# Will this change to a Trainium2 kernel pass its check?

The kernel runs 3 model parts in a row (switch, bloom560, glmedge) on the 8 cores of one Trainium2 chip. It is written with Tile and Bass and kept as a source tree under src/, which a build step joins into one file. The check builds it, runs it in the instruction-level simulator with the race detector on, and compares the outputs with a reference. The source before the change passes.

## The change

~~~diff
--- a/src/bloom560/attention.py
+++ b/src/bloom560/attention.py
@@ -4,6 +4,7 @@
     order = [(0, range(0, 4)), (1, range(0, 4)), (0, range(4, 8)), (1, range(7, 3, -1))]
     units = [(h, i, 128 * i + 128) for h, tiles in order for i in tiles]
     on_dve = (1, 3, 5, 7, 9, 13)
+    fill = range(10, 16)
     def __init__(self, k, projections):
         super().__init__(k)
         a, self.projections = k.a, projections
--- a/src/common/exchange.py
+++ b/src/common/exchange.py
@@ -66,7 +66,8 @@
         pieces = lambda rows: rows.rearrange("r j f -> r (j f)").rearrange("r (c e) -> c r e", e=2048)
         sync = self.k.nc.sync
         if len(self.parts) > 1:
-            sync.dma_start(out=rows[:, 1:, :, :], in_=every[:, 1:, :, :])
+            out, in_ = (x.rearrange("b r j f -> (r j) b f") for x in (rows[:, 1:, :, :], every[:, 1:, :, :]))
+            sync.dma_start(out=out, in_=in_)
             return
         for b in range(4):
             sync.dma_start(out=pieces(rows[b, 1:, :, :]), in_=pieces(every[b, 1:, :, :]))
--- a/src/common/softmax.py
+++ b/src/common/softmax.py
@@ -14,6 +14,7 @@
 class Units:
     key = values = s = p = pt = nat = negm = rec = back = None
     units = on_dve = ()
+    fill = ()
     def __init__(self, k):
         self.k, self.t, self.last = k, {}, len(self.units) - 1
     def wait(self, engine, *key):
@@ -32,6 +33,8 @@
         if u >= 2:
             self.wait(nc.tensor, "max", u - 2)
         out = k.a.bank(2 * (u % 2), 2)
+        if u in self.fill:
+            warm(k, 2 * (u % 2), 1)
         for x in range(0, n, 512):
             last = nc.tensor.matmul(out[:, x : min(n, x + 512)], self.q(head, tile), self.key[:, x : min(n, x + 512)], start=True, stop=True)
         self.t["score", u] = k.pe, k.pe(last)
--- a/src/switch/sections.py
+++ b/src/switch/sections.py
@@ -96,19 +96,20 @@
         masked = route.masks(k)
         outproj.begin(k)
         touch(k, pe="wo1", act="sent", dve="h1", bank=6, spare=5)
+        counted = route.count(k, masked)
         outproj.project_own(k, 0)
-        counted = route.count(k, masked)
+        route.sender(k, counted)
         outproj.project_own(k, 1)
-        route.sender(k, counted)
+        route.gated(k)
+        ready = route.receiver(k)
         outproj.select(k, outproj.project_shared(k))
         finished(k, k.act, "sent")
         finished(k, k.dve, "sent")
-        warm(k, 6, 4)
+        warm(k, 6, 2)
         rows = columns.turn_rest(k, a.bank(7)[:, 420:])
+        route.turn(k, ready)
+        columns.copy_rest(k, a.bank(7)[:, 420:], rows)
         warm(k, 6, 6)
-        route.gated(k)
-        route.turn(k, route.receiver(k))
-        columns.copy_rest(k, a.bank(7)[:, 420:], rows)
 def expert(k):
     nc, a = k.nc, k.a
     with section(
@@ -119,7 +120,6 @@
         pool="hid1 alibi2",
     ):
         touch(k, pe="compact", act="hc relu1", dve="hid1", spare=5)
-        warm(k, 6, 2)
         tail = k.pool(nc.gpsimd.memset(a.hid1[:, :, experts.SLOTS :], 0.0))
         rest(k, "sent")
         got_down = load.load_expert(k, "down")
@@ -131,5 +131,5 @@
         for _ in aside:
             pass
         experts.expand(k, hid, experts.down(k, hid, tail, got_down))
-        warm(k, 2, 8)
+        warm(k, 2, 4)
 
~~~

## Review

The change reorders the route section of src/switch/sections.py, adds warm matmuls, and reshapes one DMA. Which sections and tile names does src/switch/sections.py hold up to line 80, before the change?

~~~text
$ cat -n src/switch/sections.py | sed -n '1,80p'
1	from itertools import chain
2	from src.bloom560 import load as bloom_load
3	from src.bloom560 import prepare
4	from src.common import columns, constants
5	from src.common.norm import LN_EXP
6	from src.common.order import finished, section
7	from src.common.stream import landed, rest
8	from src.common.warm import touch, warm
9	from src.switch import attention, experts, front, load, outproj, qkv, route
10	def attend(k):
11	    nc, a = k.nc, k.a
12	    with section(
13	        k, "switch_attention",
14	        pe="ps ident zeros six x1all h1t w_raw qa1 qb1 k1 p1 pt1 v1 nat1 flip",
15	        act="ps x1all junk_s r1 colv h1t qf1 k1 v1 s1 negm1 p1 pt1 mix1b",
16	        dve="ps counti row16 colv x1all junk_v r1 h1t side k1 qf1 qa1 qb1 bias_a bias_b s1 negm1 pt1 rec1 nat1 mix1b",
17	        pool=constants.ALL + " w_raw six wext2 v1 got1a wo1",
18	    ):
19	        got_s = columns.load_sixes(k)
20	        nc.scalar.preload_act_table_set(LN_EXP)
21	        first = constants.begin(k)
22	        k.pool.wait(nc.tensor, first)
23	        warm(k, 3, 12)
24	        got_i = k.load_index()
25	        got_x = front.load_x(k, 0, 2) | front.load_x(k, 2, 2)
26	        got_w = qkv.load_w(k, qkv.K)
27	        got_x |= front.load_x(k, 4, 4)
28	        got_w |= qkv.load_w(k, qkv.Q, qkv.V)
29	        k.pid, k.pid_sp = k.find(nc.vector, got_i), k.find(nc.sync, got_i)
30	        k.half, k.half_sp = k.pid % 2, k.pid_sp % 2
31	        got_w = qkv.own_first(k, got_w, k.find(nc.gpsimd, got_i) % 2)
32	        x = front.Tokens(k, got_x)
33	        for i in range(4):
34	            x.square(i)
35	            if i % 2:
36	                x.rstd(i // 2)
37	        nc.tensor.wait_ge(*got_s)
38	        sixes = columns.turn_sixes(k, a.bank(1))
39	        for i in range(4):
40	            x.scale(i)
41	            if i % 2:
42	                x.turn(i // 2)
43	        gain = columns.copy_sixes(k, a.bank(1), sixes)
44	        warm(k, 3, 5)
45	        got_b = load.load_bias(k)
46	        load.load_out_projection(k)
47	        load.load_own_tokens(k)
48	        route.load_gates(k)
49	        load.load_expert(k, "gate")
50	        columns.load_rest(k)
51	        load.load_expert(k, "up")
52	        for engine in (nc.scalar, nc.vector):
53	            k.dve.wait(engine, gain)
54	        for b in (1, 0, 2):
55	            x.out(0, b)
56	        k.pool.wait(nc.tensor, got_w[qkv.K])
57	        first_k = qkv.project(k, qkv.K, 0, x)
58	        k.pool.wait(nc.tensor, got_w[qkv.Q])
59	        first_q = qkv.project(k, qkv.Q, 0, x)
60	        for i in range(4, 8):
61	            x.square(i)
62	        x.rstd(2)
63	        x.rstd(3)
64	        for i in range(4, 8):
65	            x.scale(i)
66	            if i % 2:
67	                x.turn(i // 2)
68	        k.dve.wait(nc.gpsimd, k.dve.n)
69	        ones = k.pool(nc.gpsimd.memset(a.v1[:, :, :, 64:65], 1.0))
70	        late = constants.build(k)
71	        k.pool.wait(nc.gpsimd, k.pool(nc.gpsimd.memset(a.got1a[:], 0.0)))
72	        k.pool.wait(nc.gpsimd, k.pool(nc.gpsimd.memset(a.wo1[64:128, 4:8, :], 0.0)))
73	        prepare.zero(k)
74	        keys = [qkv.keys(k, 0, first_k, on_act=True)]
75	        queries = qkv.queries(k, 0, first_q, on_act=True)
76	        for b in range(3):
77	            x.out(1, b)
78	        second_k = qkv.project(k, qkv.K, 1, x)
79	        k.pool.wait(nc.vector, first)
80	        own = qkv.own(k, 0, queries)
~~~

Those lines showed the Switch attention section up to line 80, with the tile names per engine, but not the route section. In the rest of the file, which engine lists and order does the route section have, and what follows it?

~~~text
$ cat -n src/switch/sections.py | sed -n '80,140p'
80	        own = qkv.own(k, 0, queries)
81	        keys.append(qkv.keys(k, 1, second_k, on_act=True))
82	        for ticket in got_b:
83	            nc.vector.wait_ge(*ticket)
84	        k.pool.wait(nc.tensor, got_w[qkv.V])
85	        attention.Attention(k, x, ones, {0: [*keys, (k.dve, own)]}, late).run()
86	def dispatch(k):
87	    a = k.a
88	    with section(
89	        k, "switch_dispatch",
90	        pe="ps ident selg compact xo got1a got1b wo1 sel h1 zeros below mown owner mine ones split blocks nrowb six eight sloperow",
91	        act="ps zeros junk_s rr h1",
92	        dve="ps gown mown rank sel pos16 selg gall mall sums mine owner split nrow nrowb cnt row16 val compact count comb expand h1 rr colv ba2 bx2",
93	    ):
94	        rest(k, "mix1b")
95	        bloom_load.load_qkv(k)
96	        masked = route.masks(k)
97	        outproj.begin(k)
98	        touch(k, pe="wo1", act="sent", dve="h1", bank=6, spare=5)
99	        outproj.project_own(k, 0)
100	        counted = route.count(k, masked)
101	        outproj.project_own(k, 1)
102	        route.sender(k, counted)
103	        outproj.select(k, outproj.project_shared(k))
104	        finished(k, k.act, "sent")
105	        finished(k, k.dve, "sent")
106	        warm(k, 6, 4)
107	        rows = columns.turn_rest(k, a.bank(7)[:, 420:])
108	        warm(k, 6, 6)
109	        route.gated(k)
110	        route.turn(k, route.receiver(k))
111	        columns.copy_rest(k, a.bank(7)[:, 420:], rows)
112	def expert(k):
113	    nc, a = k.nc, k.a
114	    with section(
115	        k, "switch_experts",
116	        pe="ps sent_in compact hc w_e_gate w_e_up hid1 w_e_down expand eo zeros",
117	        act="ps zeros colv hc relu1 eo back wraw2 wqkv2",
118	        dve="ps colv cnt ncmax flag hc relu1 hid1 eo back alibi2 wqkv2 wext2",
119	        pool="hid1 alibi2",
120	    ):
121	        touch(k, pe="compact", act="hc relu1", dve="hid1", spare=5)
122	        warm(k, 6, 2)
123	        tail = k.pool(nc.gpsimd.memset(a.hid1[:, :, experts.SLOTS :], 0.0))
124	        rest(k, "sent")
125	        got_down = load.load_expert(k, "down")
126	        bloom_load.load_out_projection(k)
127	        bloom_load.load_up(k, (0, 1))
128	        ready = experts.compaction(k)
129	        aside = chain(prepare.alongside(k), route.overflow(k))
130	        hid = experts.gate_up(k, ready, aside)
131	        for _ in aside:
132	            pass
133	        experts.expand(k, hid, experts.down(k, hid, tail, got_down))
134	        warm(k, 2, 8)
~~~

The read printed switch_dispatch (lines 86 to 111); its count, sender, gated, receiver and turn live in the module route that line 9 imports. What do count, sender, gated, receiver and turn emit on each engine, and which banks do they use?

~~~text
$ cat -n src/switch/route.py | sed -n '1,80p'
1	import concourse.bass as bass
2	from src.common.arena import BF
3	from src.common.kernel import ALU, AX, src
4	from src.switch.config import SLOTS, WINDOW
5	def load_gates(k):
6	    g, st, a = k.ins["switch_gates"], k.stream, k.a
7	    st.load(a.gall, a.gall[:], g[:, :].rearrange("(p i) c -> p i c", i=8))
8	    st.load(a.gown, a.gown[:], src(g, k.pid_sp * 256, (2048, 4), (8, 32), (1, 8)))
9	def masks(k):
10	    a, v, dve = k.a, k.nc.vector, k.dve
11	    v.tensor_scalar(a.mown[:], a.gown[:], 0.0, None, op0=ALU.not_equal)
12	    dve.wait(v, dve(v.tensor_scalar(a.mall[:], a.gall[:], 0.0, None, op0=ALU.not_equal)))
13	    dve.wait(v, dve(v.tensor_reduce(a.sums[:], a.mall[:].rearrange("p i c -> p c i"), axis=AX.X, op=ALU.add)))
14	    v.tensor_copy(a.mine[:, 0:1], a.sums[:, bass.ds(k.pid, 1)])
15	    return dve(v.tensor_tensor(a.split[:], a.owner[:, :, 0:8], a.sums[:].unsqueeze(1).broadcast_to([128, 8, 8]), op=ALU.mult))
16	def count(k, masked):
17	    nc, a, ps = k.nc, k.a, k.a.bank(7)
18	    k.dve.wait(nc.tensor, masked)
19	    nc.tensor.matmul(ps[:, 0:8], a.below[:], a.mown[:], start=True, stop=True)
20	    nc.tensor.matmul(ps[:, 16:17], a.owner[:].rearrange("p d j -> p (d j)"), a.mine[:, 0:1], start=True, stop=True)
21	    return k.pe(nc.tensor.matmul(ps[0:1, 64:128], a.ones[:, 0:1], a.split[:].rearrange("p r c -> p (r c)"), start=True, stop=True))
22	def sender(k, counted):
23	    nc, a, v, dve, pe, ps = k.nc, k.a, k.nc.vector, k.dve, k.pe, k.a.bank(7)
24	    pe.wait(v, counted)
25	    dve(v.tensor_copy(a.nrowb[:, 0:1], ps[:, 16:17]))
26	    v.tensor_copy(a.nrow[:, 0:1], ps[:, 16:17])
27	    v.tensor_copy(a.cnt[0:1, :], ps[0:1, 64:128])
28	    ranks = dve(v.scalar_tensor_tensor(a.rank[:], ps[:, 0:8], 1.0, a.mown[:], op0=ALU.add, op1=ALU.mult))
29	    dve.wait(nc.tensor, ranks)
30	    before = pe(nc.tensor.matmul(ps[:, 17:18], a.blocks[:], a.nrowb[:, 0:1], start=True, stop=True))
31	    dve.wait(v, ranks)
32	    dve.wait(v, dve(v.tensor_scalar(a.rank[:], a.rank[:], -1.0, None, op0=ALU.add)))
33	    wide = lambda x: x.unsqueeze(2).broadcast_to([128, 8, 16])
34	    for h in range(2):
35	        sel, pos = a.sel[:, h, :].rearrange("p (c j) -> p c j", c=8), a.pos16[:, h, :].unsqueeze(1).broadcast_to([128, 8, 16])
36	        last = v.tensor_tensor(sel, wide(a.rank[:]), pos, op=ALU.is_equal)
37	    dve(last)
38	    pe.wait(v, before)
39	    dve(v.tensor_copy(a.nrow[:, 1:2], ps[:, 17:18]))
40	def gated(k):
41	    a, v = k.a, k.nc.vector
42	    for h in range(2):
43	        sel, selg = (x[:, h, :].rearrange("p (c j) -> p c j", c=8) for x in (a.sel, a.selg))
44	        last = v.tensor_tensor(selg, sel, a.gown[:].unsqueeze(2).broadcast_to([128, 8, 16]), op=ALU.mult)
45	    return k.dve(last)
46	def receiver(k):
47	    a, v, dve = k.a, k.nc.vector, k.dve
48	    dve.wait(v, dve.n)
49	    v.tensor_scalar(a.val[:, 0, :], a.row16[:], a.nrow[:, 0:1], None, op0=ALU.is_lt)
50	    dve.wait(v, dve(v.tensor_scalar(a.val[:, 1, :], a.row16[:], a.nrow[:, 1:2], 1.0, op0=ALU.add, op1=ALU.add)))
51	    dve.wait(v, dve(v.tensor_tensor(a.val[:, 0, :], a.val[:, 0, :], a.val[:, 1, :], op=ALU.mult)))
52	    dve.wait(v, dve(v.tensor_scalar(a.val[:, 0, :], a.val[:, 0, :], -1.0, None, op0=ALU.add)))
53	    v.tensor_scalar(a.compact[:, 0, :], a.count[:], a.val[:, 0, 0:1], None, op0=ALU.is_equal)
54	    return dve(v.tensor_scalar(a.compact[:, 1, :], a.count[:], a.val[:, 0, 1:2], None, op0=ALU.is_equal))
55	def overflow(k):
56	    a, v, dve = k.a, k.nc.vector, k.dve
57	    one = lambda i: a.ncmax[0:1, i : i + 1]
58	    dve.wait(v, dve.n)
59	    v.tensor_reduce(one(9), a.cnt[0:1, :], axis=AX.X, op=ALU.max)
60	    dve.wait(v, dve(v.tensor_reduce(a.ncmax[0:1, 0:8], a.cnt[0:1, :].rearrange("p (r c) -> p c r", c=8), axis=AX.X, op=ALU.add)))
61	    dve.wait(v, dve(v.tensor_reduce(one(8), a.ncmax[0:1, 0:8], axis=AX.X, op=ALU.max)))
62	    dve.wait(v, dve(v.tensor_scalar(one(8), one(8), float(SLOTS), None, op0=ALU.is_gt)))
63	    dve.wait(v, dve(v.tensor_scalar(one(9), one(9), float(WINDOW), None, op0=ALU.is_gt)))
64	    dve.wait(v, dve(v.tensor_tensor(one(10), one(8), one(9), op=ALU.max)))
65	    dve(v.tensor_copy(a.flag[0:1, 0:1], one(10)))
66	    yield
67	def turn(k, ready):
68	    nc, a, v = k.nc, k.a, k.nc.vector
69	    bank = a.bank(7, dtype=BF)
70	    k.dve.wait(nc.tensor, ready)
71	    for h in range(2):
72	        nc.tensor.transpose(bank[:, 128 * h : 128 * h + 128], a.selg[:, h, :], a.ident[:])
73	        for s in range(2):
74	            last = nc.tensor.transpose(bank[:, 256 + 256 * s + 128 * h : 384 + 256 * s + 128 * h], a.compact[:, h, 128 * s : 128 * s + 128], a.ident[:])
75	    k.pe.wait(v, k.pe(last))
76	    v.tensor_copy(a.comb[:].rearrange("p h t -> p (h t)"), bank[:, 0:256])
77	    k.dve(v.tensor_copy(a.expand[:].rearrange("p s h t -> p (s h t)"), bank[:, 256:768]))
~~~

The read printed route.py in full: turn writes bank 7 bf16 columns 0 to 768, count and sender use bank 7 fp32 columns up to 128, and receiver waits on dve.n. In outproj, which waits stand in select, and which banks do project_own and project_shared use?

~~~text
$ cat -n src/switch/outproj.py | sed -n '1,80p'
1	from src.common.arena import BF
2	from src.common.kernel import ACTF, ALU
3	from src.common.norm import mean_square
4	from src.common.warm import warm
5	from src.switch.config import D, EPS
6	WIDE = ((0, 512), (512, 768))
7	def begin(k):
8	    for lo, hi in WIDE:
9	        k.nc.tensor.matmul(k.a.ps[:, lo:hi], k.a.ident[:], k.a.xo[:, lo:hi], start=True, stop=False)
10	def project_own(k, i):
11	    lo, hi = WIDE[i]
12	    for r in range(8):
13	        k.nc.tensor.matmul(k.a.ps[:, lo:hi], k.a.got1a[:, r, :], k.a.wo1[:, r, lo:hi], start=False, stop=r == 7)
14	def project_shared(k):
15	    nc, a = k.nc, k.a
16	    ticks = []
17	    for lo, hi in WIDE:
18	        for r in range(8):
19	            rows = slice(64 * (r % 2), 64 * (r % 2) + 64)
20	            last = nc.tensor.matmul(a.ps[rows, lo:hi], a.got1b[64:128, r, :], a.wo1[64:128, r // 2, lo:hi], start=False, stop=r >= 6, skip_group_check=True)
21	        ticks.append(k.pe(last))
22	    return ticks
23	def select(k, ticks):
24	    nc, a, pe, act, dve = k.nc, k.a, k.pe, k.act, k.dve
25	    v, s = nc.vector, nc.scalar
26	    for i, (lo, hi) in enumerate(WIDE):
27	        pe.wait(s, ticks[i])
28	        squared = act(mean_square(nc, s, a.junk_s[:, lo:hi], a.ps[:, lo:hi], D, a.rr[:, i : i + 1]))
29	        if i == 0:
30	            act.wait(v, squared)
31	            first = dve(v.tensor_scalar(a.rr[:, 0:1], a.rr[:, 0:1], EPS, None, op0=ALU.add))
32	    act.wait(s, squared)
33	    dve.wait(s, first)
34	    act.wait(s, act(s.activation(a.rr[:, 1:2], a.rr[:, 1:2], ACTF.Ln, bias=a.rr[:, 0:1])))
35	    rstd = act(s.activation(a.rr[:, 0:1], a.rr[:, 1:2], ACTF.Exp, scale=-0.5))
36	    warm(k, 6, 4)
37	    act.wait(v, rstd)
38	    act.wait(s, rstd)
39	    wide = dve(v.tensor_scalar_mul(a.h1[:, 0:512], a.ps[:, 0:512], a.rr[:, 0:1]))
40	    act.wait(nc.tensor, act(s.activation(a.h1[:, 512:D], a.ps[:, 512:D], ACTF.Copy, scale=a.rr[:, 0:1])))
41	    for lo, hi in WIDE[::-1]:
42	        if lo == 0:
43	            dve.wait(nc.tensor, wide)
44	        for h, eng, c, copy in ((1, v, dve, v.tensor_copy), (0, s, act, s.copy)):
45	            rows = a.ps[:, 1024 * (h + 1) + lo : 1024 * (h + 1) + hi]
46	            pe.wait(eng, pe(nc.tensor.matmul(rows, a.sel[:, h, :], a.h1[:, lo:hi], start=True, stop=True)))
47	            c(copy(a.sent[:, h, lo:hi], rows))
~~~

The change adds a warm call in Units.score of src/common/softmax.py. In lines 1 to 80 of that file, what does score wait for before it writes the bank, and what order do units, banks and waits follow?

~~~text
$ cat -n src/common/softmax.py | sed -n '1,80p'
1	from src.common.arena import BF
2	from src.common.kernel import ACTF, ALU
3	from src.common.warm import warm
4	COLUMNS = (slice(0, 65), slice(65, 130))
5	def spread(half, i, n, turned):
6	    if n == 4:
7	        return [(half.rearrange("p s (b j) -> p b s j", b=2), turned.rearrange("p (b s j) -> p b s j", b=2, s=8))]
8	    pairs, at = [], 0
9	    while n:
10	        m, b, s = 2 - i % 2 if n > 1 else 1, i // 2, 4 * (i % 2)
11	        pairs.append((half[:, s : s + 4 * m, 32 * b : 32 * b + 32], turned[:, at : at + 128 * m].rearrange("p (s j) -> p s j", j=32)))
12	        i, n, at = i + m, n - m, at + 128 * m
13	    return pairs
14	class Units:
15	    key = values = s = p = pt = nat = negm = rec = back = None
16	    units = on_dve = ()
17	    def __init__(self, k):
18	        self.k, self.t, self.last = k, {}, len(self.units) - 1
19	    def wait(self, engine, *key):
20	        counter, tick = self.t[key]
21	        counter.wait(engine, tick)
22	    def place(self, u):
23	        return self.units[u][1] % 4
24	    def mixed(self, u):
25	        return (6 + u // 4 % 2 if u < self.last else 7 - u // 4 % 2), self.place(u)
26	    def halves(self, u):
27	        n = self.units[u][2] // 128
28	        mid = (n + 1) // 2 if u == self.last else n
29	        return [(i, lo, hi, bank) for i, lo, hi, bank in ((0, 0, mid, 4 + u % 2), (1, mid, n, 0)) if lo < hi]
30	    def score(self, u):
31	        k, nc, (head, tile, n) = self.k, self.k.nc, self.units[u]
32	        if u >= 2:
33	            self.wait(nc.tensor, "max", u - 2)
34	        out = k.a.bank(2 * (u % 2), 2)
35	        for x in range(0, n, 512):
36	            last = nc.tensor.matmul(out[:, x : min(n, x + 512)], self.q(head, tile), self.key[:, x : min(n, x + 512)], start=True, stop=True)
37	        self.t["score", u] = k.pe, k.pe(last)
38	    def maximum(self, u):
39	        k, v, (head, tile, n) = self.k, self.k.nc.vector, self.units[u]
40	        self.wait(v, "score", u)
41	        if u >= 2:
42	            self.wait(v, "exp", u - 2, 0)
43	        self.t["max", u] = k.dve, k.dve(v.tensor_tensor_reduce(
44	            out=self.s[:, u % 2, 0:n], in0=k.a.bank(2 * (u % 2), 2)[:, 0:n], in1=self.bias(head, tile, n), scale=-1.0, scalar=3.0e38,
45	            op0=ALU.add, op1=ALU.min, accum_out=self.negm[:, u : u + 1],
46	        ))
47	    def exp(self, u):
48	        k, s = self.k, self.k.nc.scalar
49	        self.wait(s, "max", u)
50	        if u >= 2:
51	            self.wait(s, "turn", u - 2, 0)
52	        for i, lo, hi, _ in self.halves(u):
53	            x = slice(128 * lo, 128 * hi)
54	            self.t["exp", u, i] = k.act, k.act(s.activation(self.p[:, u % 2, x], self.s[:, u % 2, x], ACTF.Exp, bias=self.negm[:, u : u + 1], scale=-1.0))
55	    def turn(self, u, only=slice(None)):
56	        k, nc = self.k, self.k.nc
57	        for i, lo, hi, bank in self.halves(u)[only]:
58	            self.wait(nc.tensor, "exp", u, i)
59	            if u >= 2:
60	                self.wait(nc.tensor, *(("max", u - 1) if i else ("copy", u - 2, 0)))
61	            for j in range(lo, hi):
62	                last = nc.tensor.transpose(k.a.bank(bank, dtype=BF)[:, 128 * (j - lo) : 128 * (j - lo) + 128], self.weights(self.p[:, u % 2, :], j), k.a.ident[:])
63	            self.t["turn", u, i] = k.pe, k.pe(last)
64	    def copy(self, u):
65	        k, nc = self.k, self.k.nc
66	        on_dve = u in self.on_dve or u == self.last
67	        eng, c, copy = (nc.vector, k.dve, nc.vector.tensor_copy) if on_dve else (nc.scalar, k.act, nc.scalar.copy)
68	        for i, lo, hi, bank in self.halves(u):
69	            self.wait(eng, "turn", u, i)
70	            if u >= 2 and not i:
71	                self.wait(eng, "mix", u - 2)
72	            self.t["copy", u, i] = c, c(copy(self.pt[:, u % 2, 128 * lo : 128 * hi], k.a.bank(bank, dtype=BF)[:, 0 : 128 * (hi - lo)]))
73	    def mix(self, u):
74	        k, nc, (bank, place), taken = self.k, self.k.nc, self.mixed(u), COLUMNS[self.units[u][0]]
75	        if u % 4 == 0 and u >= 8:
76	            self.wait(nc.tensor, "sent", u - 8)
77	        if u == self.last:
78	            self.wait(nc.tensor, "sent", u - 7)
79	        out, v, n = k.a.bank(bank)[:, 128 * place : 128 * place + 65], self.values[:].rearrange("p j h e -> p j (h e)"), self.units[u][2] // 128
80	        for i, lo, hi, _ in self.halves(u):
~~~

The softmax change calls warm, and the section change moves and shortens warm calls. In src/common/warm.py, what does warm write, which operands does it read, and what does touch do with its banks?

~~~text
$ cat -n src/common/warm.py | sed -n '1,60p'
1	from src.common.kernel import ACTF
2	def warm(k, bank, n):
3	    out = k.a.bank(bank) if isinstance(bank, int) else bank
4	    for _ in range(n):
5	        k.nc.tensor.matmul(out, k.a.zeros[:, 0:128], k.a.zeros[:], start=True, stop=True)
6	def touch(k, pe="", act="", dve="", bank=7, spare=6):
7	    nc, column = k.nc, k.a.first_column
8	    for name in pe.split():
9	        nc.tensor.matmul(k.a.bank(bank)[0:1, 0:1], column(name), k.a.zeros[:, 0:1], start=True, stop=True)
10	    for names, eng, c, row in ((act, nc.scalar, k.act, 0), (dve, nc.vector, k.dve, 32)):
11	        cells = [column(name) for name in names.split()] + [k.a.bank(spare)[row : row + 1, 0:1]]
12	        for cell in cells:
13	            rows = slice(0, 128) if cell.shape[0] == 128 else slice(row, row + 1)
14	            last = eng.activation(cell, k.a.zeros[rows, 0:1], ACTF.Copy) if eng is nc.scalar else eng.memset(cell, 0.0)
15	        c.wait(eng, c(last))
16	    return k.dve.n
~~~

Those files showed that warm reads zeros and writes a full bank, that score waits on max of u-2, and that select copies banks 2 to 5 into sent. Hazards so far: memory shared by selg, compact, val or sel with tiles still read when they are now written early; zeros in the bloom560 attention section. Which lines place the names in the arena?

~~~text
$ grep -rnE '\b(compact|selg|val|expand|comb)\b' src
src/bloom560/sections.py:15:        pe="ps comb back_in ident z2 zeros vrows vquads wraw2 ba2 wext2 bx2",
src/bloom560/sections.py:19:        touch(k, pe="comb", act="z2t", dve="y0b z2")
src/switch/experts.py:11:            last = chain(nc, outs[t], ((a.sent_in[:, h, t::KT], a.compact[:, h, 0:SLOTS]) for h in range(2)))
src/switch/experts.py:63:def expand(k, hid, done):
src/switch/experts.py:71:            last = chain(nc, out, ((a.expand[:, s, h, :], a.eo[:, s, lo:hi]) for s in range(2)))
src/switch/fallback.py:37:    nc.vector.memset(a.comb[:], 0.0)
src/switch/sections.py:90:        pe="ps ident selg compact xo got1a got1b wo1 sel h1 zeros below mown owner mine ones split blocks nrowb six eight sloperow",
src/switch/sections.py:92:        dve="ps gown mown rank sel pos16 selg gall mall sums mine owner split nrow nrowb cnt row16 val compact count comb expand h1 rr colv ba2 bx2",
src/switch/sections.py:116:        pe="ps sent_in compact hc w_e_gate w_e_up hid1 w_e_down expand eo zeros",
src/switch/sections.py:121:        touch(k, pe="compact", act="hc relu1", dve="hid1", spare=5)
src/switch/sections.py:133:        experts.expand(k, hid, experts.down(k, hid, tail, got_down))
src/switch/route.py:43:        sel, selg = (x[:, h, :].rearrange("p (c j) -> p c j", c=8) for x in (a.sel, a.selg))
src/switch/route.py:44:        last = v.tensor_tensor(selg, sel, a.gown[:].unsqueeze(2).broadcast_to([128, 8, 16]), op=ALU.mult)
src/switch/route.py:49:    v.tensor_scalar(a.val[:, 0, :], a.row16[:], a.nrow[:, 0:1], None, op0=ALU.is_lt)
src/switch/route.py:50:    dve.wait(v, dve(v.tensor_scalar(a.val[:, 1, :], a.row16[:], a.nrow[:, 1:2], 1.0, op0=ALU.add, op1=ALU.add)))
src/switch/route.py:51:    dve.wait(v, dve(v.tensor_tensor(a.val[:, 0, :], a.val[:, 0, :], a.val[:, 1, :], op=ALU.mult)))
src/switch/route.py:52:    dve.wait(v, dve(v.tensor_scalar(a.val[:, 0, :], a.val[:, 0, :], -1.0, None, op0=ALU.add)))
src/switch/route.py:53:    v.tensor_scalar(a.compact[:, 0, :], a.count[:], a.val[:, 0, 0:1], None, op0=ALU.is_equal)
src/switch/route.py:54:    return dve(v.tensor_scalar(a.compact[:, 1, :], a.count[:], a.val[:, 0, 1:2], None, op0=ALU.is_equal))
src/switch/route.py:72:        nc.tensor.transpose(bank[:, 128 * h : 128 * h + 128], a.selg[:, h, :], a.ident[:])
src/switch/route.py:74:            last = nc.tensor.transpose(bank[:, 256 + 256 * s + 128 * h : 384 + 256 * s + 128 * h], a.compact[:, h, 128 * s : 128 * s + 128], a.ident[:])
src/switch/route.py:76:    v.tensor_copy(a.comb[:].rearrange("p h t -> p (h t)"), bank[:, 0:256])
src/switch/route.py:77:    k.dve(v.tensor_copy(a.expand[:].rearrange("p s h t -> p (s h t)"), bank[:, 256:768]))
src/switch/plan.py:20:        ("sel", [2, 128], BF), ("comb", [2, 128], BF), ("compact", [2, 256], BF), ("expand", [2, 2, 128], BF),
src/switch/plan.py:46:    ("rank", [8], F32), ("val", [2, 2], F32), ("nrow", [2], F32), ("nrowb", [2], BF), ("cnt", [64], F32), ("selg", [2, 128], BF), ("ncmax", [12], F32), ("flag", [2], I32), end=WU2 + 65_536,
src/switch/combine.py:7:            last = nc.tensor.matmul(a.ps[:, lo:hi], a.comb[:, h, :], a.back_in[:, h, lo:hi], start=False, stop=h == 1, skip_group_check=True)
~~~

The grep pointed to src/switch/plan.py lines 20 and 46 for sel, comb, compact, expand, val and selg. Which tiles lie beside or over these?

~~~text
$ cat -n src/switch/plan.py | sed -n '1,75p'
1	from src.common.arena import A0, BF, F32, I32, W0, WU2, stack
2	from src.switch.config import SLOTS
3	E0 = W0
4	N0 = WU2 + 37_376
5	PLAN = {
6	    **stack(E0, ("w_e_gate", [6, 1536], BF), ("w_e_up", [6, 1536], BF), ("w_e_down", [12, 768], BF), end=WU2),
7	    **stack(N0, ("w_raw", [3, 6, 192], BF), ("six", [1032], BF), ("eight", [1024], BF), end=N0 + 11_520),
8	    **stack(N0 + 11_520, ("wo1", [8, 768], BF), end=WU2 + 65_536),
9	    **stack(WU2 + 28_672, ("xo", [768], BF)),
10	    **stack(WU2 + 30_720, ("bias_a", [1920], BF), ("bias_b", [1408], BF), end=N0),
11	    **stack(A0, ("x1all", [8, 768], BF), ("h1t", [6, 1024], BF)),
12	    **stack(A0, ("s1", [2, 1024], F32), ("p1", [2, 1024], BF), ("nat1", [4, 64], BF)),
13	    **stack(WU2 + 24_576, ("pt1", [2, 1024], BF)),
14	    **stack(A0 + 45_088, ("qf1", [1024], BF), end=A0 + 48_160),
15	    **stack(A0 + 24_576, ("qa1", [1024], BF), ("k1", [1024], BF), ("v1", [8, 2, 65], BF), ("qb1", [512], BF), ("mix1a", [8, 128], BF), ("got1a", [8, 128], BF)),
16	    **stack(A0 + 22_016, ("mix1b", [8, 64], BF)),
17	    **stack(A0 + 42_016, ("got1b", [8, 64], BF)),
18	    **stack(
19	        A0 + 35_872,
20	        ("sel", [2, 128], BF), ("comb", [2, 128], BF), ("compact", [2, 256], BF), ("expand", [2, 2, 128], BF),
21	        ("sent_in", [2, 768], BF), ("back_in", [2, 768], BF),
22	    ),
23	    **stack(WU2 + 21_504, ("junk_v", [768], BF), ("junk_s", [768], BF)),
24	    **stack(
25	        A0,
26	        ("h1", [768], BF), ("sent", [2, 768], BF), ("hc", [6, SLOTS], BF), ("hid1", [12, 192], BF), ("eo", [2, 768], BF),
27	        ("back", [2, 768], BF), ("relu1", [2, SLOTS], F32), end=A0 + 22_016,
28	    ),
29	    **stack(
30	        A0 + 48_160,
31	        ("r1", [8], F32), ("negm1", [12], F32), ("rec1", [4], F32), ("rr", [2], F32), end=A0 + 48_640,
32	    ),
33	}
34	FALLBACK = stack(
35	    A0 + 18_912,
36	    ("ft", [6, 128], BF), ("facc", [768], F32), ("fw", [2, 6, 128], BF), ("fd", [768], BF), ("frelu", [128], F32),
37	    ("fhid", [128], BF), ("fgate", [1], F32), ("fterm", [2, 768], BF), end=A0 + 35_872,
38	)
39	ROUTE = stack(
40	    WU2 + 61_184,
41	    ("count", [256], F32),
42	    ("pos16", [2, 16], F32),
43	    ("row16", [2], F32),
44	    ("counti", [256], I32),
45	    ("gown", [8], BF), ("gall", [8, 8], BF), ("mown", [8], BF), ("mall", [8, 8], BF), ("sums", [8], F32), ("mine", [8], BF), ("owner", [8, 16], BF), ("split", [8, 8], BF),
46	    ("rank", [8], F32), ("val", [2, 2], F32), ("nrow", [2], F32), ("nrowb", [2], BF), ("cnt", [64], F32), ("selg", [2, 128], BF), ("ncmax", [12], F32), ("flag", [2], I32), end=WU2 + 65_536,
47	)
~~~

plan.py offsets put got1a up to A0+35872, sel from there, got1b at A0+42016 and wo1 below WU2+61184, so no early route write lands on them. Open: gated now reads sel with no dve wait after the sel write of route.py line 36. The grep pointed to src/bloom560/sections.py. Which section of that file runs attention with the new fill, and does its pe list hold zeros?

~~~text
$ cat -n src/bloom560/sections.py | sed -n '1,80p'
1	from src.bloom560 import attention, front, load, mlp, outproj, prepare
2	from src.bloom560.config import FT
3	from src.common.kernel import ACTF
4	from src.common.norm import LN_EXP
5	from src.common.order import finished, section
6	from src.common.stream import rest
7	from src.common.warm import touch, warm
8	from src.glmedge import front as glm_front
9	from src.glmedge import load as glm_load
10	from src.glmedge import mlp as glm_mlp
11	from src.switch import combine
12	def begin(k):
13	    with section(
14	        k, "bloom_norm",
15	        pe="ps comb back_in ident z2 zeros vrows vquads wraw2 ba2 wext2 bx2",
16	        act="ps zeros y0b mv2 z2t",
17	        dve="ps y0b st2 mv2 z2 cols bias2",
18	    ):
19	        touch(k, pe="comb", act="z2t", dve="y0b z2")
20	        k.act.wait(k.nc.scalar, k.act(k.nc.scalar.activation(k.a.y0b[:, 767:768], k.a.zeros[:, 0:1], ACTF.Copy)))
21	        warm(k, 4, 2)
22	        ticks = combine.combine(k)
23	        summed = prepare.bias_sums(k)
24	        front.norm(k, *ticks)
25	        finished(k, k.dve, "z2t")
26	        prepare.biases(k, summed)
27	def attend(k):
28	    with section(
29	        k, "bloom_attention",
30	        pe="ps ident wqkv2 zall2_0 zall2_1 vt2 qa2 qb2 k2 p2 pt2 v2 nat2 zeros",
31	        act="ps zeros bias2 qa2 vt2 v2 s2 negm2 p2 pt2 mix2",
32	        dve="ps bias2 qa2 qb2 k2 v2 alibi2 negm2 s2 pt2 rec2 nat2 mix2",
33	        pool="strip3",
34	    ):
35	        glm_front.constants(k)
36	        touch(k, pe="wqkv2", act="qa2 vt2 v2 p2", dve="k2 qb2 s2 mix2")
37	        prepare.pad(k)
38	        warm(k, 3, 10)
39	        rest(k, "z2t")
40	        load.load_up(k, (2, 3))
41	        load.load_row_biases(k)
42	        load.load_down(k, range(4))
43	        attention.attention(k)
44	def project(k):
45	    nc = k.nc
46	    with section(
47	        k, "bloom_outproj",
48	        pe="ps zeros ones brow2 ident y0b got2 wo2 z3 hid2 wu2_0 wu2_1 wu2_2 wu2_3 wd2_0 wd2_1",
49	        act="ps zeros mv2 shift2 z3 colv hid2 cols",
50	        dve="ps st2 mv2 shift2 z3 colv own3 strip3",
51	    ):
52	        touch(k, pe="wo2 wu2_0 wu2_1 wu2_2 wu2_3 wd2_0 wd2_1", act="hid2", dve="z3 h3t")
53	        rest(k, "mix2")
54	        glm_load.load_gate_up(k)
55	        outproj.begin(k)
56	        warm(k, 2, 4)
57	        ticks = outproj.project(k)
58	        k.pe.wait(nc.sync, ticks[-1])
59	        glm_load.load_down(k)
60	        ready = outproj.norm(k, ticks)
61	        finished(k, k.act, "h3t")
62	        finished(k, k.dve, "h3t")
63	        glm_front.own_rows(k)
64	        gelu = mlp.up(k, 0, ready)
65	        for lo, _ in outproj.HALVES:
66	            outproj.row_bias(k, 1, lo)
67	        mlp.down(k, 0, 0, range(8), gelu)
68	def neighbour(k):
69	    nc = k.nc
70	    with section(
71	        k, "bloom_neighbour",
72	        pe="ps h3p hid2 wu2_0 wu2_1 wu2_2 wu2_3 wd2_0 wd2_1 wd2_2 wd2_3",
73	        act="colv w3g",
74	        dve="colv w3g",
75	    ):
76	        gelu = mlp.up(k, 1)
77	        finished(k, k.act, "ps", "hid2", "cols")
78	        nc.scalar.preload_act_table_set(LN_EXP)
79	        gate = glm_mlp.Fold(k, k.a.w3g)
80	        gate.multiply()
~~~

The fill loop's zeros stands in the bloom_attention list at line 30 of src/bloom560/sections.py. The shared Units class was printed up to line 80 of src/common/softmax.py; the bloom560 subclass adds fill over units 10 to 15. In src/bloom560/attention.py, which beside work runs in banks 0 to 3, and does q wait on a copy that the added warm now precedes?

~~~text
$ cat -n src/bloom560/attention.py | sed -n '1,75p'
1	from src.bloom560.qkv import K, Q, TURNED, V, Projection
2	from src.common.softmax import Units, spread
3	class Attention(Units):
4	    order = [(0, range(0, 4)), (1, range(0, 4)), (0, range(4, 8)), (1, range(7, 3, -1))]
5	    units = [(h, i, 128 * i + 128) for h, tiles in order for i in tiles]
6	    on_dve = (1, 3, 5, 7, 9, 13)
7	    def __init__(self, k, projections):
8	        super().__init__(k)
9	        a, self.projections = k.a, projections
10	        self.key, self.values = a.k2, a.v2
11	        self.s, self.p, self.pt, self.nat, self.negm, self.rec, self.back = a.s2, a.p2, a.pt2, a.nat2, a.negm2, a.rec2, a.ident
12	    def wait_for(self, c, *what):
13	        for m in what:
14	            for counter, tick in self.projections[c].ticks[m]:
15	                counter.wait(self.k.nc.tensor, tick)
16	    def score(self, u):
17	        if u % 8 == 0:
18	            self.wait_for(u // 8, Q, K)
19	        if u == 9:
20	            self.wait_for(1, TURNED)
21	        super().score(u)
22	    def turn(self, u, *only):
23	        if u == 1:
24	            self.wait_for(0, V)
25	        super().turn(u, *only)
26	    def mix(self, u):
27	        if u % 8 == 0:
28	            self.wait_for(u // 8, TURNED)
29	        super().mix(u)
30	    def q(self, head, tile):
31	        return (self.k.a.qb2 if head else self.k.a.qa2)[:, 128 * tile : 128 * tile + 128]
32	    def bias(self, head, tile, n):
33	        return self.k.a.alibi2[:, head, 1024 - n : 1024]
34	    def weights(self, p, j):
35	        return p[:, 128 * j : 128 * j + 128]
36	    def sent(self, g, i, n, turned, on_act):
37	        return spread(self.k.a.mix2[64 * (g % 2) : 64 * (g % 2) + 64, :, 64 * (g // 2) : 64 * (g // 2) + 64], i, n, turned)
38	def attention(k):
39	    one, two = Projection(k, 0, (1, 0, 5, 7)), Projection(k, 1, (1, 3, 3, 3))
40	    first, second = range(3), range(3, 6)
41	    one.project(K)
42	    one.take(K)
43	    one.project(Q)
44	    one.take(Q)
45	    one.project(V, first)
46	    Attention(k, (one, two)).run({
47	        (1, "score"): lambda: (one.project(V, second), one.take(V)),
48	        (2, "score"): lambda: two.project(K, first), (2, "turn"): one.turn,
49	        (3, "score"): lambda: (two.project(K, second), two.take(K)),
50	        (3, "mix"): lambda: two.project(Q, first, one.ticks[Q]),
51	        (4, "turn"): lambda: two.project(Q, second), (5, "score"): lambda: two.take(Q),
52	        (5, "turn"): lambda: two.project(V, first, two.ticks[K]),
53	        (6, "turn"): lambda: two.project(V, second), (7, "score"): lambda: two.take(V),
54	        (8, "score"): two.turn,
55	    })
~~~

src/bloom560/attention.py shows two.turn at step 8 as the last beside work, so from unit 10 on q has no extra wait, while the projections use banks 0, 1, 3, 5 and 7. In the projection code, in which bank does two.turn write, and who reads it before unit 10's warm?

~~~text
$ cat -n src/bloom560/qkv.py | sed -n '1,60p'
1	from src.bloom560.config import KIN
2	from src.common.arena import BF
3	from src.common.kernel import ACTF, ALU
4	Q, K, V, TURNED = range(4)
5	class Projection:
6	    def __init__(self, k, c, banks):
7	        self.k, self.c, self.banks, self.ticks, self.projected = k, c, banks, {}, {}
8	        self.z = (k.a.zall2_1 if c else k.a.zall2_0)[:]
9	    def project(self, m, steps=range(KIN), free=()):
10	        a, nc = self.k.a, self.k.nc
11	        for counter, tick in free:
12	            counter.wait(nc.tensor, tick)
13	        bank, z = a.bank(self.banks[m]), self.z.rearrange("p r k (b j) -> p k b r j", b=2)
14	        for t in steps:
15	            last = nc.tensor.matmul(bank.rearrange("p (b r j) -> p b r j", b=2, r=8), a.wqkv2[:, t, m, :], z[:, t, :, :, :], start=t == 0, stop=t == KIN - 1)
16	        if steps[-1] == KIN - 1:
17	            self.projected[m] = self.k.pe(last)
18	    def take(self, m):
19	        k, a, c, v, s = self.k, self.k.a, self.c, self.k.nc.vector, self.k.nc.scalar
20	        cols, bank, head_a, head_b = slice(512 * c, 512 * c + 512), a.bank(self.banks[m]), slice(0, 64), slice(64, 128)
21	        if m == V:
22	            k.pe.wait(s, self.projected[V])
23	            self.ticks[V] = [(k.act, k.act(s.activation(a.vt2[:, cols], bank, ACTF.Identity, bias=a.bias2[:, 2:3])))]
24	            return
25	        k.pe.wait(v, self.projected[m])
26	        if m == K:
27	            self.ticks[K] = [(k.dve, k.dve(v.tensor_scalar(a.k2[:, cols], bank, a.bias2[:, 1:2], None, op0=ALU.add)))]
28	            return
29	        k.pe.wait(s, self.projected[Q])
30	        one = k.act(s.activation(a.qa2[head_a, cols], bank[head_a, :], ACTF.Identity, bias=a.bias2[head_a, 3:4], scale=0.125))
31	        two = k.dve(v.tensor_scalar(a.qb2[head_b, cols], bank[head_b, :], a.bias2[head_b, 0:1], 0.125, op0=ALU.add, op1=ALU.mult))
32	        self.ticks[Q] = [(k.act, one), (k.dve, two)]
33	    def turn(self):
34	        k, a, c, nc = self.k, self.k.a, self.c, self.k.nc
35	        for counter, tick in self.ticks[V]:
36	            counter.wait(nc.tensor, tick)
37	        vt = a.bank(self.banks[TURNED], dtype=BF)[:, 0:512]
38	        for i in range(4):
39	            last = nc.tensor.transpose(vt[:, 128 * i : 128 * i + 128], a.vt2[:, 512 * c + 128 * i : 512 * c + 128 * i + 128], a.ident[:])
40	        k.pe.wait(nc.scalar, k.pe(last))
41	        out = a.v2[:, 4 * c : 4 * c + 4, :, 0:64]
42	        self.ticks[TURNED] = [(k.act, k.act(nc.scalar.copy(out, vt.rearrange("p (i h e) -> p i h e", i=4, h=2))))]
~~~

qkv.py puts two.turn in bank 3, released by score's wait at unit 9, so the fill banks 0 and 2 stay ordered by max. The sel read in gated stays exposed. Does the check of the changed kernel report a race there?

## Verdict

1. The change moves count ahead of project_own(0), sender ahead of project_own(1), and gated and receiver ahead of outproj.select, puts route.turn and copy_rest ahead of warm(k, 6, 6), shortens or drops other warms, adds fill warms, and reshapes the DMA in src/common/exchange.py.
2. Placement: sel to expand start at A0+35872, where got1a ends; got1b starts at A0+42016; wo1 ends at WU2+61184, where ROUTE starts. The early route writes hit no tile that is still read.
3. Bank 7: tensor writes and Vector reads alternate with pe and dve waits (route.py 24 to 39, 70, 75). Closed.
4. Fill warms: score waits for max of u-2 first; bloom_attention lists zeros; two.turn uses bank 3. Closed.
5. DMA: both views are reordered alike, and the elements match. Likely harmless.
6. sel is written at route.py 34 to 37 and read by gated at 44, both on Vector. After dve(last) come pe.wait(v, before) and the nrow copy; before was issued after ranks, which precedes sel, so it proves nothing about sel. Before the change, select put dve.wait(s, first) and act.wait(v, rstd) in between; first follows sel on Vector, so sel was complete. Now gated runs directly after sender with no such wait.
7. receiver's dve.wait comes after gated. The detector's rule for Vector was not seen; it likely reports sel. This risk weighs most: data race.

Forecast: data race.

## The check

~~~text
tile_stack_switch_bloom560_glmedge.py: 40 modules, 1842 lines
E   concourse.bass_interp.WorkerRaceCondition: Worker process crashed during simulation: 1 (exit code 1), 2 (exit code 1), 3 (exit code 1), 4 (exit code 1), 5 (exit code 1), 6 (exit code 1), 7 (exit code 1), 8 (exit code 1)
E   Worker 1 raised bass_rust.RaceCondition: Single-core race (core 0)
E   READ(timed_kernel/sel_132) without proper synchronization with prior op WRITE(timed_kernel/sel_132) which is DVE instruction #86, but this READ is only synchronized with DVE instructions through #85.
E   Prior Instruction I-1131 : DVE TensorTensor wait:S[dve]>=63 out=[dt.bfloat16@timed_kernel/sel_132_set:[[256, 128], [1, 128]]] in=[dt.float32@timed_kernel/rank_163_set:[[8, 128], [1, 8], [0, 16]], dt.float32@timed_kernel/pos16_152_set:[[32, 128], [0, 8], [1, 16]]] op=AluOpType.is_equal  layer=timed_kernel
E   Current Instruction I-1143 : DVE TensorTensor out=[dt.bfloat16@timed_kernel/selg_168_set:[[256, 128], [1, 128]]] in=[dt.bfloat16@timed_kernel/sel_132_set:[[256, 128], [1, 128]], dt.bfloat16@timed_kernel/gown_155_set:[[8, 128], [1, 8], [0, 16]]] op=AluOpType.mult  layer=timed_kernel
E   Prior WRITE AP: PhysicalAccessPattern(ap=[[256, 128], [1, 128]], offset=0, dtype=dt.bfloat16, dynamic_ap_info=None, memref='timed_kernel/sel_132', memsetref='timed_kernel/sel_132_set', shape_register=None, bass_ap=None)
E   Current READ AP: PhysicalAccessPattern(ap=[[256, 128], [1, 128]], offset=0, dtype=dt.bfloat16, dynamic_ap_info=None, memref='timed_kernel/sel_132', memsetref='timed_kernel/sel_132_set', shape_register=None, bass_ap=None)
E   Shadow view of prior WRITE:478
E   Shadow view of current READ:478
E   Prior Instruction Traceback:
E     File "test_sim_stack_switch_bloom560_glmedge.py", line 1161, in test_tile_stack_switch_bloom560_glmedge
E       _rtest()
E     File "test_sim_stack_switch_bloom560_glmedge.py", line 867, in test_tile_stack_switch_bloom560_glmedge
E       _ret = tile_stack_switch_bloom560_glmedge_kernel(tc, ins, outs)
E     File "src/main.py:32, in tile_stack_switch_bloom560_glmedge_kernel
E       schedule__run(k)
E     File "src/schedule.py:15, in schedule__run
E       switch_sections__dispatch(k)
E     File "src/switch/sections.py:101, in switch_sections__dispatch
E       switch_route__sender(k, counted)
E     File "src/switch/route.py:36, in switch_route__sender
E       last = v.tensor_tensor(sel, wide(a.rank[:]), pos, op=common_kernel__ALU.is_equal)
E   Current Instruction Traceback:
E     File "test_sim_stack_switch_bloom560_glmedge.py", line 1161, in test_tile_stack_switch_bloom560_glmedge
E       _rtest()
E     File "test_sim_stack_switch_bloom560_glmedge.py", line 867, in test_tile_stack_switch_bloom560_glmedge
E       _ret = tile_stack_switch_bloom560_glmedge_kernel(tc, ins, outs)
E     File "src/main.py:32, in tile_stack_switch_bloom560_glmedge_kernel
E       schedule__run(k)
E     File "src/schedule.py:15, in schedule__run
E       switch_sections__dispatch(k)
E     File "src/switch/sections.py:103, in switch_sections__dispatch
E       switch_route__gated(k)
E     File "src/switch/route.py:44, in switch_route__gated
E       last = v.tensor_tensor(selg, sel, a.gown[:].unsqueeze(2).broadcast_to([128, 8, 16]), op=common_kernel__ALU.mult)
E   caused by RuntimeError: in instruction I-1143: OpDebugInfo(OpDebugInfoData { op_name: None, tensorizer_id: None, filename: Some("tile_stack_switch_bloom560_glmedge.py"), lineno: Some(1514), bass_funcname: Some("switch_route__gated"), kernel_name: Some("test_tile_stack_switch_bloom560_glmedge:timed_kernel"), 
E   (The other workers' errors are in this exception's `raised`, and on stderr.)
1 failed
~~~

## Finding the cause

The output showed the race detector naming sel: route.py line 36 writes it, line 44 reads it in gated, and the read knew Vector instructions only through #85, not #86. This patch puts a wait on the sel ticket in sender. Does the check then pass?

The message is a RaceCondition: the read of sel in gated (src/switch/route.py line 44) follows the write of sel at line 36 (DVE instruction #86) but is synchronized with DVE only through #85. The change calls route.gated in src/switch/sections.py after sender and project_own(1), ahead of outproj.select; on Vector it now follows sender directly. sender tickets the sel write with dve(last) at line 37, and pe.wait(v, before) proves only ranks, which stands ahead of sel. Before the change, select stood between: its dve.wait(s, first) and act.wait(v, rstd) carried the finished sel back to Vector. The moved gated call lost that order.

~~~diff
--- a/src/switch/route.py
+++ b/src/switch/route.py
@@ -34,7 +34,7 @@
     for h in range(2):
         sel, pos = a.sel[:, h, :].rearrange("p (c j) -> p c j", c=8), a.pos16[:, h, :].unsqueeze(1).broadcast_to([128, 8, 16])
         last = v.tensor_tensor(sel, wide(a.rank[:]), pos, op=ALU.is_equal)
-    dve(last)
+    dve.wait(v, dve(last))
     pe.wait(v, before)
     dve(v.tensor_copy(a.nrow[:, 1:2], ps[:, 17:18]))
 def gated(k):
~~~

The check likely passes: Vector waits for the ticket of the second sel write, which covers both halves, before gated reads sel. The wait is on an earlier Vector instruction, so it can close no cycle. The early routing, the fill warms and the reshaped DMA stay as the change made them.

~~~text
tile_stack_switch_bloom560_glmedge.py: 40 modules, 1842 lines
Relative error of output 0 in the simulator: 4.141e-03
Relative error of output 1 in the simulator: 6.897e-03
Relative error of output 2 in the simulator: 8.034e-03
1 passed
~~~

## Why

The change to src/switch/sections.py calls route.gated before outproj.select. In src/switch/route.py, sender writes sel at line 36 and gated reads it at line 44, both on Vector. In the changed kernel the wait between them was pe.wait(v, before), and before was issued after a wait for ranks, a ticket from ahead of the sel write. Before the change, select's dve.wait(s, first) and act.wait(v, rstd) carried a Vector ticket later than sel back to Vector. The changed kernel raised RaceCondition on sel: the write was DVE instruction #86, the read was synchronized only through #85. Turning dve(last) into dve.wait(v, dve(last)) in sender, and nothing else, gave a pass. Here gated's read of sel held where Vector's waits covered the sel write, through select or directly, and raced where they did not.

Read before the verdict: src/switch/sections.py:1-80, src/switch/sections.py:80-140, src/switch/route.py:1-80, src/switch/outproj.py:1-80, src/common/softmax.py:1-80, src/common/warm.py:1-60, src/switch/plan.py:1-75, src/bloom560/sections.py:1-80, src/bloom560/attention.py:1-75, src/bloom560/qkv.py:1-60.
